# Will this change to a Trainium2 kernel pass its check?

The kernel runs 3 model parts in a row (gte, moonl, ernie) on the 8 cores of one Trainium2 chip. It is written with Tile and Bass and kept as a source tree under src/, which a build step joins into one file. The check builds it, runs it in the instruction-level simulator with the race detector on, and compares the outputs with a reference. The source before the change passes.

## The change

~~~diff
--- a/src/common/attention.py
+++ b/src/common/attention.py
@@ -3,7 +3,7 @@
     pe, s = k.nc.tensor, k.s
     def score(n):
         if n >= a.slots:
-            pe.wait_ge(s.dg, a.m0 + n - a.slots + 1)
+            pe.wait_ge(s.rd, a.m0 + n - a.slots + 1)
         a.scores(n).then_inc(s.sm, 1)
     def mix(h, i):
         if i == 0 and h >= 2:
@@ -28,6 +28,14 @@
             if i:
                 mix(h, i - 1)
         mix(h, a.t - 1)
+def pool(k, a):
+    pool, s = k.nc.gpsimd, k.s
+    for n in range(a.tiles[-1][-1] + 1):
+        rows = a.bank_m(n).shape[0]
+        if rows < 128:
+            pool.wait_ge(s.dg, a.m0 + n)
+        pool.wait_ge(s.rd, a.m0 + n + 1)
+        pool.tensor_scalar(a.diag[:rows, n, :rows], k.c.id[:rows, :rows], a.mx[:rows, n : n + 1], -1.0, op0=ALU.mult, op1=ALU.mult).then_inc(s.dg, 1)
 def act(k, a):
     act, s = k.nc.scalar, k.s
     def normal(h):
@@ -50,8 +58,6 @@
         rows = ps.shape[0]
         dve.wait_ge(s.sm, a.m0 + n + 1)
         dve.tensor_reduce(a.mx[:rows, n : n + 1], ps, axis=AX.X, op=ALU.max).then_inc(s.rd, 1)
-        dve.wait_ge(s.rd, a.m0 + n + 1)
-        dve.tensor_scalar(a.diag[:rows, n, :rows], k.c.id[:rows, :rows], a.mx[:rows, n : n + 1], -1.0, op0=ALU.mult, op1=ALU.mult).then_inc(s.dg, 1)
     def normal(h):
         dve.wait_ge(s.ls, 2 * (a.h0 + h) + 2)
         for out, mixed, recip in a.normal(h):
--- a/src/common/consts.py
+++ b/src/common/consts.py
@@ -9,7 +9,7 @@
 PLAN = stack(
     CONST, CONST_END,
     ("id_f", (P, P), F32), ("id", (P, P), BF), ("ones", (P, P), BF), ("mask_f", (P, P), F32), ("mask", (P, P), BF), ("swap_f", (P, P), F32),
-    ("b_rows", (2, 192), BF), ("qkb", (P, 4), F32), ("pick", (P, 2), F32), ("par_rows", (NROWS, P), BF), ("par", (P, NROWS), F32), ("ecs_rows", (1, 128), BF), ("ecs_rep", (1, 2, 64, 2), BF), ("ecs", (P, 2), F32), ("eps", (P, 2), F32), ("zero", (P, 512), BF),
+    ("b_rows", (2, 256), BF), ("qkb", (P, 4), F32), ("pick", (P, 2), F32), ("par_rows", (NROWS, P), BF), ("par", (P, NROWS), F32), ("ecs_rows", (1, 128), BF), ("ecs_rep", (1, 2, 64, 2), BF), ("ecs", (P, 2), F32), ("eps", (P, 2), F32), ("zero", (P, 256), BF),
 )
 def tables(nc):
     r, i = np.divmod(np.arange(P), 16)
@@ -27,11 +27,12 @@
 def act_loads(k):
     nc, c, ins, s = k.nc, k.c, k.ins, k.s
     nc.scalar.dma_start(c.id_f[:], k.tables["id_f"][:, :]).then_inc(s.boot, 16)
+    nc.scalar.wait_ge(s.ones, 1)
     for j, n in enumerate("qk"):
-        row, bias = c.b_rows[j : j + 1, :], ins[f"gte_b_{n}"][:].unsqueeze(0)
-        pair = "o (%s d) -> o x h d"
-        nc.scalar.dma_start(row[:, 0:128].rearrange(pair % "x h", h=2, x=2), bias[:, 0:128].rearrange(pair % "h x", h=2, x=2)).then_inc(s.par_in, 16)
-        nc.scalar.dma_start(row[:, 128:192], bias[:, 128:192]).then_inc(s.par_in, 16)
+        rows = c.b_rows[j : j + 1, :].rearrange("o (b x h d) -> o b x h d", b=2, x=2, h=2)
+        bias = ins[f"gte_b_{n}"][:].unsqueeze(0).rearrange("o (h x d) -> o x h d", h=3, x=2)
+        nc.scalar.dma_start(rows[:, 0], bias[:, :, 0:2]).then_inc(s.par_in, 16)
+        nc.scalar.dma_start(rows[:, 1, :, 0], bias[:, :, 2]).then_inc(s.par_in, 16)
 def pool_loads(k):
     c, ins, s = k.c, k.ins, k.s
     moves = [(c.par_rows[row : row + n, :], ins[name][:].rearrange("(t p) -> t p", p=P)) for name, (row, n) in ROWS.items()]
@@ -42,6 +43,7 @@
     assert len(moves) == PARAMS
 def pool(k):
     nc, c, s = k.nc, k.c, k.s
+    nc.gpsimd.memset(c.b_rows[:], 0.0)
     nc.gpsimd.memset(c.zero[:], 0.0)
     nc.gpsimd.memset(c.eps[:, 0:1], 1e-5)
     nc.gpsimd.memset(c.eps[:, 1:2], 1e-6)
--- a/src/gte/attn.py
+++ b/src/gte/attn.py
@@ -1,29 +1,26 @@
 from types import SimpleNamespace
 from src.common import attention, exchange
 from src.gte.config import SCALE, TILES
-DIAG = (((0, 0, 0, 128), (128, 1, 0, 128), (256, 2, 0, 64)), ((0, 2, 64, 64), (64, 3, 0, 128), (192, 4, 0, 128)), ((0, 5, 0, 128), (128, 6, 0, 128), (256, 7, 0, 64)))
 def describe(k):
     nc, g = k.nc, k.g
+    diag = g.diag[:].rearrange("p n q -> p (n q)")
     def queries(h):
-        return g.qB[:] if h == 2 else g.qm[:, 320 * h : 320 * h + 320]
+        return g.q[:, 1, :] if h == 2 else g.qm[:, 320 * h : 320 * h + 320]
     def keys(h):
-        return g.kB if h == 2 else g.kA
+        return g.kk[:, h // 2]
     def bank_m(n):
         return k.bank.f32(2 * (n % 2), 640, rows=(0, 64 if n == 7 else 128))
     def bank_t(h, i):
         return k.bank.f32(4 + (5 * h + i) % 2, 320)
     def scores(n):
-        q = g.qm[:, 128 * n : 128 * n + 128] if n < 5 else g.qB[:, 128 * (n - 5) : min(320, 128 * (n - 4))]
+        q = g.qm[:, 128 * n : 128 * n + 128] if n < 5 else g.q[:, 1, 128 * (n - 5) : min(320, 128 * (n - 4))]
         for cols in (slice(0, 512), slice(512, 640)):
             last = nc.tensor.matmul(bank_m(n)[:, cols], q, keys(n // 5 * 2)[:, cols], start=True, stop=True)
         return last
     def scores_t(h, i):
         st = bank_t(h, i)
         nc.tensor.matmul(st, keys(h)[:, 128 * i : 128 * i + 128], queries(h), start=True, stop=False)
-        for j, (first, n, row, rows) in enumerate(DIAG[h]):
-            on = slice(row, row + rows)
-            last = nc.tensor.matmul(st[:, first : first + rows], k.c.ones[on, :], g.diag[on, n, on], start=False, stop=j == 2)
-        return last
+        return nc.tensor.matmul(st, k.c.ones[:], diag[:, 320 * h : 320 * h + 320], start=False, stop=True)
     def bank_v(h):
         return k.bank.f32(6 + h % 2, 320)
     def values(h, i):
@@ -41,7 +38,7 @@
     return SimpleNamespace(tiles=TILES, t=5, slots=2, m0=0, t0=0, h0=0, scores=scores, scores_t=scores_t, values=values, bank_m=bank_m, bank_t=bank_t,
                            weights=lambda h, i: g.pT[:, h % 2, i, :], scale=SCALE, mx=g.mx, diag=g.diag, sums=sums, normal=normal)
 def pe(k, a):
-    k.nc.tensor.wait_ge(k.s.rp, 30)
+    k.nc.tensor.wait_ge(k.s.rp, 15)
     k.nc.tensor.wait_ge(k.s.vv, 3)
     k.nc.tensor.wait_ge(k.s.ones, 2)
     attention.pe(k, a)
--- a/src/gte/loads.py
+++ b/src/gte/loads.py
@@ -4,12 +4,10 @@
 def inputs(k):
     g, ins = k.g, k.ins
     x = ins["gte_x"][:, :].rearrange("(k p) d -> p k d", p=128)
-    out = [load(f"x{tile}", g.x[:, tile, :], x[:, tile, :]) for tile in ORDER]
-    for j, n in enumerate(("cos", "sin")):
-        out.append(load(n, g.cs[:, j], ins[f"gte_{n}"][:, :].rearrange("(k p) d -> p k d", p=128)))
-    for n in "kqv":
-        out.append(load(f"w{n}", getattr(g, f"w{n}")[:], ins[f"gte_w_{n}"][:, :].rearrange("(p t) n -> p t n", p=128)))
-    return out + [load("bv", g.bv[:], ins["gte_b_v"][:].partition_broadcast(128))]
+    x = [load(f"x{tile}", g.x[:, tile, :], x[:, tile, :]) for tile in ORDER]
+    cs = [load(n, g.cs[:, j], ins[f"gte_{n}"][:, :].rearrange("(k p) d -> p k d", p=128)) for j, n in enumerate(("cos", "sin"))]
+    w = [load(f"w{n}", getattr(g, f"w{n}")[:], ins[f"gte_w_{n}"][:, :].rearrange("(p t) n -> p t n", p=128)) for n in "kqv"]
+    return x[:1] + cs + x[1:2] + w[:1] + x[2:] + w[1:] + [load("bv", g.bv[:], ins["gte_b_v"][:].unsqueeze(0))]
 def own(k):
     g, x = k.g, k.ins["gte_x"][:, :].rearrange("(j r) d -> r j d", r=8)[bass.ds(k.pid, 1)]
     return [load("xo", g.xo[0:64, :], x[:, 16:80, :].squeeze(0)), load("xo", g.xo[64:80, :], x[:, 0:16, :].squeeze(0))]
--- a/src/gte/plan.py
+++ b/src/gte/plan.py
@@ -7,11 +7,11 @@
 IN = stack(
     W2, W3,
     ("x", (P, 5, 768), BF), ("cs", (P, 2, 5, 32), BF), ("cs4", (P, 5, 2, 128), BF), ("wq", (P, 6, 192), BF), ("wk", (P, 6, 192), BF), ("wv", (P, 6, 192), BF),
-    ("wqh", (P, 6, 128), BF), ("wkh", (P, 6, 128), BF), ("bv", (P, 192), BF), ("xT", (P, 6, 640), BF), ("cosT", (P, 640), BF), ("sinT", (P, 640), BF),
+    ("wqh", (P, 6, 2, 128), BF), ("wkh", (P, 6, 2, 128), BF), ("bv", (1, 192), BF), ("xT", (P, 6, 640), BF),
 )
 ATT = stack(
     ACTS, ACTS_END,
-    ("mixA", (P, 320), BF), ("mixB", (P, 320), BF), ("rawA", (P, 960), BF), ("rawB", (64, 960), BF), ("qA", (P, 320), BF), ("qm", (P, 640), BF), ("qB", (64, 320), BF), ("kA", (P, 640), BF), ("kB", (64, 640), BF), ("t", (P, 4, 320), BF),
+    ("mixA", (P, 320), BF), ("mixB", (P, 320), BF), ("cosT", (P, 640), BF), ("sinT", (P, 640), BF), ("raw", (P, 3, 2, 320), BF), ("q", (P, 2, 320), BF), ("qm", (P, 640), BF), ("kk", (P, 2, 640), BF), ("t", (P, 2, 2, 320), BF),
     ("v", (P, 5, 320), BF), ("pT", (P, 2, 5, 320), BF), ("diag", (P, 8, 128), BF), ("mx", (P, 8), F32), ("rc", (P, 2, 320), F32),
 )
 ACT = stack(
--- a/src/gte/qkv.py
+++ b/src/gte/qkv.py
@@ -1,10 +1,10 @@
 from concourse import bass
-from src.common.isa import ACT, ALU
+from src.common.isa import ACT, ALU, spread
 from src.common.stream import landed
 BANKS = ((4, 5), (6, 7), (0, 1))
 VBANKS = ((2, (0, 1)), (3, (2, 3)), (4, (4,)))
 def block_bank(k, b, part):
-    return k.bank.f32(BANKS[b][part], 320, rows=(0, 64 if part else 128))
+    return k.bank.f32(BANKS[b][part], 320)
 def v_bank(k, i):
     bank, tiles = VBANKS[i]
     return k.bank.f32(bank, 192 * len(tiles)).rearrange("p (t n) -> p t n", n=192)
@@ -15,79 +15,77 @@
         if b == 0:
             pe.wait_ge(s.xt_d, 2)
             pe.wait_ge(s.xt_a, 1)
-            pe.wait_ge(s.wh, 2)
+            pe.wait_ge(s.wh, 4)
             pe.wait_ge(s.par, 1)
         elif b == 1:
             pe.wait_ge(s.xt_a, 2)
             pe.wait_ge(s.xt_d, 3)
         else:
-            pe.wait_ge(s.wh, 4)
+            pe.wait_ge(s.wh, 8)
         cols = bass.ds(mine * 320, 320) if b == 2 else slice(320 * b, 320 * b + 320)
-        for part, w in enumerate((g.wqh, g.wq) if b == 2 else (g.wkh, g.wk)):
+        w = g.wqh if b == 2 else g.wkh
+        for part in range(2):
             for t in range(6):
-                last = pe.matmul(block_bank(k, b, part), w[:, t, 128:192] if part else w[:, t, :], g.xT[:, t, cols], start=t == 0, stop=t == 5)
+                last = pe.matmul(block_bank(k, b, part), w[:, t, part, :], g.xT[:, t, cols], start=t == 0, stop=t == 5)
             last.then_inc(s.qk, 1)
     landed(k, pe, "wv")
+    landed(k, pe, "bv")
     pe.wait_ge(s.tab, 2)
     for i, (_, tiles) in enumerate(VBANKS):
         if i == 2:
             pe.wait_ge(s.raw, 1)
         for j, tile in enumerate(tiles):
+            pe.matmul(v_bank(k, i)[:, j], k.c.ones[0:1, :], g.bv[:], start=True, stop=False)
             for t in range(6):
-                last = pe.matmul(v_bank(k, i)[:, j], g.xT[:, t, tile * 128 : tile * 128 + 128], g.wv[:, t, :], start=t == 0, stop=t == 5)
+                last = pe.matmul(v_bank(k, i)[:, j], g.xT[:, t, tile * 128 : tile * 128 + 128], g.wv[:, t, :], start=False, stop=t == 5)
         last.then_inc(s.vp, 1)
 def act(k):
     act, g, s = k.nc.scalar, k.g, k.s
     act.wait_ge(s.par, 1)
     for b in range(3):
-        j = 0 if b == 2 else 1
-        for part, (raw, bias) in enumerate(((g.rawA, k.c.qkb[:, j : j + 1]), (g.rawB, k.c.qkb[0:64, 2 + j : 3 + j]))):
+        for part in range(2):
             act.wait_ge(s.qk, 2 * b + part + 1)
-            act.activation(raw[:, 320 * b : 320 * b + 320], block_bank(k, b, part), ACT.Identity, bias=bias).then_inc(s.raw, 1)
-def rotate(k, b, out_a, out_b, cols):
+            j = 2 * part + (b < 2)
+            act.activation(g.raw[:, b, part, :], block_bank(k, b, part), ACT.Identity, bias=k.c.qkb[:, j : j + 1]).then_inc(s.raw, 1)
+    act.wait_ge(s.ones, 2)
+    for i, (_, tiles) in enumerate(VBANKS):
+        act.wait_ge(s.vp, i + 1)
+        out = g.v[:, tiles[0] : tiles[-1] + 1, :].rearrange("p t (h d) -> p t h d", d=64)[:, :, 0::2]
+        act.copy(out, v_bank(k, i).rearrange("p t (h d) -> p t h d", h=3)).then_inc(s.vv, 1)
+def rotate(k, b, out, cols):
     dve, g, s = k.nc.vector, k.g, k.s
-    a, bb = g.rawA[:, 320 * b : 320 * b + 320], g.rawB[:, 320 * b : 320 * b + 320]
-    t = [g.t[:, j] for j in range(4)]
-    mul = lambda out, x, y: dve.tensor_tensor(out, x, y, op=ALU.mult).then_inc(s.rp, 1)
-    if b:
-        dve.wait_ge(s.rp, 9 * b)
-    dve.wait_ge(s.raw, 2 * b + 1)
-    mul(t[0], a, g.cosT[:, cols])
-    mul(t[1][0:64], a[64:128], g.sinT[64:128, cols])
-    mul(t[1][64:128], a[0:64], g.sinT[0:64, cols])
+    both = lambda ap: spread(ap, 1, 2)
+    dve.wait_ge(s.rp, 4 * b)
     dve.wait_ge(s.raw, 2 * b + 2)
-    mul(t[2][0:64], bb, g.cosT[0:64, cols])
-    dve.wait_ge(s.rp, 9 * b + 3)
-    dve.tensor_tensor(out_a, t[0], t[1], op=ALU.add).then_inc(s.rp, 1)
-    mul(t[3][0:32], bb[32:64], g.sinT[32:64, cols])
-    mul(t[3][32:64], bb[0:32], g.sinT[0:32, cols])
-    dve.wait_ge(s.rp, 9 * b + 7)
-    dve.tensor_tensor(out_b[0:32], t[2][0:32], t[3][0:32], op=ALU.subtract).then_inc(s.rp, 1)
-    dve.tensor_tensor(out_b[32:64], t[2][32:64], t[3][32:64], op=ALU.add).then_inc(s.rp, 1)
+    x = g.raw[:, b]
+    dve.tensor_tensor(g.t[:, 1][0:64], x[64:128], both(g.sinT[64:128, cols]), op=ALU.mult).then_inc(s.rp, 1)
+    dve.tensor_tensor(g.t[:, 1][64:128], x[0:64], both(g.sinT[0:64, cols]), op=ALU.mult).then_inc(s.rp, 1)
+    dve.tensor_tensor(g.t[:, 0], x, both(g.cosT[:, cols]), op=ALU.mult).then_inc(s.rp, 1)
+    dve.wait_ge(s.rp, 4 * b + 3)
+    dve.tensor_tensor(out, g.t[:, 0], g.t[:, 1], op=ALU.add).then_inc(s.rp, 1)
 def dve(k):
     dve, g, s = k.nc.vector, k.g, k.s
     dve.wait_ge(s.tab, 2)
     for b in range(2):
         cols = slice(320 * b, 320 * b + 320)
-        rotate(k, b, g.kA[:, cols], g.kB[:, cols], cols)
-    rotate(k, 2, g.qA[:], g.qB[:], bass.ds(k.pid_dve % 2 * 320, 320))
-    dve.wait_ge(s.rp, 27)
+        rotate(k, b, g.kk[:, :, cols], cols)
+    rotate(k, 2, g.q[:], bass.ds(k.pid_dve % 2 * 320, 320))
+    dve.wait_ge(s.rp, 12)
     for j, (out, cols) in enumerate(((slice(0, 320), slice(0, 320)), (slice(320, 384), slice(256, 320)), (slice(384, 640), slice(0, 256)))):
-        dve.tensor_scalar(g.qm[:, out], g.qA[:, cols], k.c.pick[:, min(j, 1) : min(j, 1) + 1], None, op0=ALU.mult).then_inc(s.rp, 1)
-    landed(k, dve, "bv")
-    for i, (_, tiles) in enumerate(VBANKS):
-        dve.wait_ge(s.vp, i + 1)
-        heads = lambda ap: ap.rearrange("p t (h d) -> p t h d", h=3)
-        out = g.v[:, tiles[0] : tiles[-1] + 1, :]
-        out = out.rearrange("p t (h d) -> p t h d", d=64)[:, :, 0::2]
-        bias = g.bv[:].rearrange("p (h d) -> p h d", h=3).unsqueeze(1).to_broadcast([128, len(tiles), 3, 64])
-        dve.tensor_tensor(out, heads(v_bank(k, i)), bias, op=ALU.add).then_inc(s.vv, 1)
+        dve.tensor_scalar(g.qm[:, out], g.q[:, 0, cols], k.c.pick[:, min(j, 1) : min(j, 1) + 1], None, op0=ALU.mult).then_inc(s.rp, 1)
 def pool(k):
     pool, g, s = k.nc.gpsimd, k.g, k.s
     for dst, src, name in ((g.wkh, g.wk, "wk"), (g.wqh, g.wq, "wq")):
+        rows = dst[:].rearrange("p t b (x h d) -> p t b x h d", x=2, h=2)
+        cols = src[:].rearrange("p t (h x d) -> p t h x d", h=3, x=2)
         landed(k, pool, name)
         for x in range(2):
-            half = src[:, :, 0:128].rearrange("p t (h x d) -> p t x h d", h=2, x=2)[:, :, x]
-            pool.tensor_copy(dst[:].rearrange("p t (x h d) -> p t x h d", x=2, h=2)[:, :, x], half).then_inc(s.wh, 1)
+            pool.tensor_copy(rows[:, :, 0, x], cols[:, :, 0:2, x]).then_inc(s.wh, 1)
+            pool.tensor_copy(rows[:, :, 1, x, 0], cols[:, :, 2, x]).then_inc(s.wh, 1)
     pool.memset(g.v[:].rearrange("p t (h d) -> p t h d", d=64)[:, :, 1::2], 1.0).then_inc(s.ones, 1)
+def pool_zeros(k):
+    g = k.g
+    for w in (g.wkh, g.wqh):
+        k.nc.gpsimd.memset(w[:].rearrange("p t b (x h d) -> p t b x h d", x=2, h=2)[:, :, 1, :, 1], 0.0)
+    k.nc.gpsimd.memset(g.diag[:, 7, :], 0.0)
 
--- a/src/gte/turn.py
+++ b/src/gte/turn.py
@@ -29,8 +29,9 @@
             last = pe.transpose(x_bank(k, n)[:, t, :], g.x[:, tile, t::6], k.c.id[:])
         last.then_inc(s.xp, 1)
     pe.wait_ge(s.par_in, 64)
-    pe.transpose(k.bank.bf(4, 2), k.c.b_rows[:, 0:128], k.c.id[:2, :2])
-    pe.transpose(k.bank.bf(4, 2, rows=(0, 64), at=2), k.c.b_rows[:, 128:192], k.c.id[:2, :2]).then_inc(s.csp, 1)
+    for part in range(2):
+        last = pe.transpose(k.bank.bf(4, 2, at=2 * part), k.c.b_rows[:, 128 * part : 128 * part + 128], k.c.id[:2, :2])
+    last.then_inc(s.csp, 1)
     pe.wait_ge(s.cs4, 3)
     for j in range(2):
         for tile in range(5):
@@ -61,8 +62,7 @@
     for n in (0, 2):
         evacuate(k, nc.vector.tensor_copy, nc.vector, n, s.xt_d)
     nc.vector.wait_ge(s.csp, 1)
-    nc.vector.tensor_copy(c.qkb[:, 0:2], k.bank.bf(4, 2))
-    nc.vector.tensor_copy(c.qkb[0:64, 2:4], k.bank.bf(4, 2, rows=(0, 64), at=2)).then_inc(s.par, 1)
+    nc.vector.tensor_copy(c.qkb[:], k.bank.bf(4, 4)).then_inc(s.par, 1)
     evacuate(k, nc.vector.tensor_copy, nc.vector, 4, s.xt_d)
     table(k, nc.vector.tensor_copy, nc.vector, 0, k.g.cosT)
 def act(k):
--- a/src/moonl/attn.py
+++ b/src/moonl/attn.py
@@ -18,9 +18,8 @@
         st = bank_t(h, b)
         nc.tensor.matmul(st, m.mk[:, h, 128 * b : 128 * b + 128], m.mq[:, h, 128 * b :], start=True, stop=False)
         nc.tensor.matmul(st[:, 0:128], k.c.mask[:], k.c.id[:], start=False, stop=False)
-        for qb in range(b, BLOCKS):
-            last = nc.tensor.matmul(st[:, 128 * (qb - b) : 128 * (qb - b) + 128], k.c.ones[:], m.mdiag[:, 4 * h + qb, :], start=False, stop=qb == BLOCKS - 1)
-        return last
+        diag = m.mdiag[:, 4 * h + b : 4 * h + 4].rearrange("p n q -> p (n q)")
+        return nc.tensor.matmul(st, k.c.ones[:], diag, start=False, stop=True)
     def bank_v(h):
         return k.bank.f32(6 + h, 512)
     def weights(h, b):
--- a/src/schedule.py
+++ b/src/schedule.py
@@ -28,9 +28,9 @@
 from src.moonl import rows as m_rows
 def loads(k):
     s, gate = k.s, stream.gate
-    land = [(k.g.land0, 12, 80), (k.m.land1, 16, 64)]
-    clear = [stream.load("land", dst[:].rearrange("p r n -> p (r n)").rearrange("p (x n) -> p x n", n=512),
-                         k.c.zero[:rows].unsqueeze(1).to_broadcast([rows, n, 512])) for dst, n, rows in land]
+    land = [(k.g.land0, 24, 80), (k.m.land1, 32, 64)]
+    clear = [stream.load("land", dst[:].rearrange("p r n -> p (r n)").rearrange("p (x n) -> p x n", n=256),
+                         k.c.zero[:rows].unsqueeze(1).to_broadcast([rows, n, 256])) for dst, n, rows in land]
     items = g_loads.own(k) + m_loads.queries(k) + [gate(s.ones, 1)] + clear
     items += [gate(s.nm, 3)] + g_loads.up_w(k)
     items += [gate(s.no, 1)] + g_loads.down_w(k) + m_loads.latent(k) + m_loads.out_w(k)[:4]
@@ -55,9 +55,11 @@
 def pool(k):
     nc, s = k.nc, k.s
     consts.pool(k)
+    g_qkv.pool_zeros(k)
     consts.pool_loads(k)
     g_turn.pool(k)
     g_qkv.pool(k)
+    attention.pool(k, k.ga)
     g_attn.pool(k)
     g_oproj.pool(k)
     m_inp.pool(k)
@@ -68,6 +70,7 @@
     m_proj.pool(k)
     m_lift.pool(k)
     g_rows.pool(k)
+    attention.pool(k, k.ma)
     e_mlp.clear(k)
     m_attn.pool(k)
     m_oproj.pool(k)
~~~

## Review

The change moves the diagonal writes to the Pool engine and rearranges several tiles. Question: in which order does src/schedule.py run the Pool and PE parts, and where would the two attention Pool parts stand?

~~~text
$ cat -n src/schedule.py | sed -n '28,107p'
28	from src.moonl import rows as m_rows
29	def loads(k):
30	    s, gate = k.s, stream.gate
31	    land = [(k.g.land0, 12, 80), (k.m.land1, 16, 64)]
32	    clear = [stream.load("land", dst[:].rearrange("p r n -> p (r n)").rearrange("p (x n) -> p x n", n=512),
33	                         k.c.zero[:rows].unsqueeze(1).to_broadcast([rows, n, 512])) for dst, n, rows in land]
34	    items = g_loads.own(k) + m_loads.queries(k) + [gate(s.ones, 1)] + clear
35	    items += [gate(s.nm, 3)] + g_loads.up_w(k)
36	    items += [gate(s.no, 1)] + g_loads.down_w(k) + m_loads.latent(k) + m_loads.out_w(k)[:4]
37	    items += [gate(s.pt, 1), gate(s.up, 4)] + m_loads.out_w(k)[4:] + m_loads.gate_w(k)
38	    items += [gate(s.rq, 6), gate(s.qx, 1)] + m_loads.up_w(k)[:5]
39	    items += [gate(s.nm, 5)] + m_loads.up_w(k)[5:]
40	    items += [gate(s.no, 5)] + m_loads.down_w(k) + e_loads.keys(k)
41	    items += [gate(s.pt, 2)] + e_loads.proj(k) + e_loads.values(k) + e_loads.out_w(k) + e_loads.mlp_w(k)
42	    return items
43	def sp(k):
44	    nc, s = k.nc, k.s
45	    first = g_loads.inputs(k) + g_loads.out_w(k) + g_loads.gate_w(k)
46	    stream.issue(k, first, window=sems.RING)
47	    k.pid = nc.sync.partition_id()
48	    rest = loads(k)
49	    k.at = stream.places(first + rest)
50	    stream.issue(k, rest, len(first))
51	    for arrived, n, done in ((s.l0, 2, s.done0), (s.l1, 4, s.done1)):
52	        nc.sync.wait_ge(s.rw, n)
53	        nc.sync.wait_ge(arrived, FIRST_GOT)
54	        nc.sync.nop().then_inc(done, 1)
55	def pool(k):
56	    nc, s = k.nc, k.s
57	    consts.pool(k)
58	    consts.pool_loads(k)
59	    g_turn.pool(k)
60	    g_qkv.pool(k)
61	    g_attn.pool(k)
62	    g_oproj.pool(k)
63	    m_inp.pool(k)
64	    for t in range(8):
65	        m_reorder.pool(k, t)
66	    g_mlp.pool(k)
67	    stream.landed(k, nc.gpsimd, "land")
68	    m_proj.pool(k)
69	    m_lift.pool(k)
70	    g_rows.pool(k)
71	    e_mlp.clear(k)
72	    m_attn.pool(k)
73	    m_oproj.pool(k)
74	    m_mlp.pool(k)
75	    e_oproj.pool(k)
76	    m_rows.pool(k)
77	    e_mlp.pool(k)
78	    nc.gpsimd.wait_ge(s.sent, 18 * SENT)
79	def pe(k):
80	    k.pid_pe = k.nc.tensor.partition_id()
81	    g_turn.pe(k)
82	    g_qkv.pe(k)
83	    g_attn.pe(k, k.ga)
84	    g_turn.pe_own(k)
85	    params.pe(k)
86	    g_oproj.pe(k)
87	    g_mlp.pe(k)
88	    m_inp.pe(k)
89	    m_proj.pe(k)
90	    g_rows.pe(k)
91	    m_lift.pe(k)
92	    m_attn.pe(k, k.ma)
93	    m_oproj.pe(k)
94	    m_mlp.pe(k, lambda g: [e_keys.pe(k, n) for n in range(3 * g, 3 * g + 3)])
95	    e_qkv.pe(k)
96	    e_attn.pe(k)
97	    m_rows.pe(k)
98	    e_oproj.pe(k)
99	    e_mlp.pe(k)
100	    e_mlp.finish_pe(k)
101	def act(k):
102	    consts.act_loads(k)
103	    k.nc.scalar.preload_act_table_set("natural_log_exp_and_others")
104	    g_turn.act(k)
105	    g_qkv.act(k)
106	    attention.act(k, k.ga)
107	    g_turn.act_own(k)
~~~

src/schedule.py lines 55-78 give the Pool order: the new GTE loop would stand between g_qkv.pool and g_attn.pool, the new moonl loop between g_rows.pool and e_mlp.clear. Question: how are b_rows, ones and zero written and signalled in src/common/consts.py, and on which engines?

~~~text
$ cat -n src/common/consts.py | sed -n '1,75p'
1	import numpy as np
2	from src.common.arena import CONST, CONST_END, stack
3	from src.common.isa import BF, F32, P
4	BIG = -float(2**100)
5	ROWS = {"gte_g_a": (0, 6), "gte_b_a": (6, 6), "gte_g_m": (12, 6), "gte_b_m": (18, 6), "moonl_g_a": (24, 8), "moonl_g_m": (32, 8),
6	        "moonl_g_c": (40, 2), "ernie_g_a": (42, 8), "ernie_g_m": (50, 8)}
7	NROWS = 58
8	PARAMS = 13
9	PLAN = stack(
10	    CONST, CONST_END,
11	    ("id_f", (P, P), F32), ("id", (P, P), BF), ("ones", (P, P), BF), ("mask_f", (P, P), F32), ("mask", (P, P), BF), ("swap_f", (P, P), F32),
12	    ("b_rows", (2, 192), BF), ("qkb", (P, 4), F32), ("pick", (P, 2), F32), ("par_rows", (NROWS, P), BF), ("par", (P, NROWS), F32), ("ecs_rows", (1, 128), BF), ("ecs_rep", (1, 2, 64, 2), BF), ("ecs", (P, 2), F32), ("eps", (P, 2), F32), ("zero", (P, 512), BF),
13	)
14	def tables(nc):
15	    r, i = np.divmod(np.arange(P), 16)
16	    token = 8 * i + r
17	    mask = np.where(token[:, None] >= token[None, :], 0.0, BIG).astype(np.float32)
18	    swap = np.zeros((P, P), np.float32)
19	    even = np.arange(0, P, 2)
20	    swap[even + 1, even] = -1.0
21	    swap[even, even + 1] = 1.0
22	    return {"id_f": nc.inline_tensor(np.eye(P, dtype=np.float32), "id_tab"), "mask_f": nc.inline_tensor(mask, "mask_tab"),
23	            "swap_f": nc.inline_tensor(swap, "swap_tab")}
24	def col(k, name):
25	    row, n = ROWS[name]
26	    return k.c.par[:, row : row + n]
27	def act_loads(k):
28	    nc, c, ins, s = k.nc, k.c, k.ins, k.s
29	    nc.scalar.dma_start(c.id_f[:], k.tables["id_f"][:, :]).then_inc(s.boot, 16)
30	    for j, n in enumerate("qk"):
31	        row, bias = c.b_rows[j : j + 1, :], ins[f"gte_b_{n}"][:].unsqueeze(0)
32	        pair = "o (%s d) -> o x h d"
33	        nc.scalar.dma_start(row[:, 0:128].rearrange(pair % "x h", h=2, x=2), bias[:, 0:128].rearrange(pair % "h x", h=2, x=2)).then_inc(s.par_in, 16)
34	        nc.scalar.dma_start(row[:, 128:192], bias[:, 128:192]).then_inc(s.par_in, 16)
35	def pool_loads(k):
36	    c, ins, s = k.c, k.ins, k.s
37	    moves = [(c.par_rows[row : row + n, :], ins[name][:].rearrange("(t p) -> t p", p=P)) for name, (row, n) in ROWS.items()]
38	    moves += [(c.ecs_rows[:, 64 * j : 64 * j + 64], ins[f"ernie_{n}"][:, :]) for j, n in enumerate(("cos", "sin"))]
39	    moves += [(getattr(c, n)[:], k.tables[n][:, :]) for n in ("mask_f", "swap_f")]
40	    for dst, src in moves:
41	        k.nc.gpsimd.dma_start(dst, src).then_inc(s.prm, 16)
42	    assert len(moves) == PARAMS
43	def pool(k):
44	    nc, c, s = k.nc, k.c, k.s
45	    nc.gpsimd.memset(c.zero[:], 0.0)
46	    nc.gpsimd.memset(c.eps[:, 0:1], 1e-5)
47	    nc.gpsimd.memset(c.eps[:, 1:2], 1e-6)
48	    nc.gpsimd.memset(c.ones[:], 1.0).then_inc(s.ones, 1)
~~~

src/common/consts.py line 48 shows the ones tile and semaphore ones written last on gpsimd, after zero and eps, and line 12 holds the tiles the change resizes. Question: which waits and increments of rd, dg and sm does src/common/attention.py hold, and does scores_t wait for each diagonal?

~~~text
$ cat -n src/common/attention.py | sed -n '1,80p'
1	from src.common.isa import ACT, ALU, AX
2	def pe(k, a):
3	    pe, s = k.nc.tensor, k.s
4	    def score(n):
5	        if n >= a.slots:
6	            pe.wait_ge(s.dg, a.m0 + n - a.slots + 1)
7	        a.scores(n).then_inc(s.sm, 1)
8	    def mix(h, i):
9	        if i == 0 and h >= 2:
10	            pe.wait_ge(s.nm, a.h0 + h - 1)
11	        pe.wait_ge(s.p, a.t0 + a.t * h + i + 1)
12	        last = a.values(h, i)
13	        if i == a.t - 1:
14	            last.then_inc(s.pv, 1)
15	    for n in a.tiles[0]:
16	        score(n)
17	    for h, tiles in enumerate(a.tiles):
18	        ahead = a.tiles[h + 1] if h + 1 < len(a.tiles) else ()
19	        for i in range(a.t):
20	            n = a.t * h + i
21	            if n >= 2:
22	                pe.wait_ge(s.p, a.t0 + n - 1)
23	            if i == 0:
24	                pe.wait_ge(s.dg, a.m0 + tiles[-1] + 1)
25	            a.scores_t(h, i).then_inc(s.st, 1)
26	            if i < len(ahead):
27	                score(ahead[i])
28	            if i:
29	                mix(h, i - 1)
30	        mix(h, a.t - 1)
31	def act(k, a):
32	    act, s = k.nc.scalar, k.s
33	    def normal(h):
34	        sums, recip = a.sums(h)
35	        act.wait_ge(s.pv, a.h0 + h + 1)
36	        act.activation(recip, sums, ACT.Ln).then_inc(s.ls, 1)
37	        act.wait_ge(s.ls, 2 * (a.h0 + h) + 1)
38	        act.activation(recip, recip, ACT.Exp, scale=-1.0).then_inc(s.ls, 1)
39	    for h in range(len(a.tiles)):
40	        for i in range(a.t):
41	            act.wait_ge(s.st, a.t0 + a.t * h + i + 1)
42	            act.activation(a.weights(h, i), a.bank_t(h, i), ACT.Exp, scale=a.scale).then_inc(s.p, 1)
43	            if h and i == 1:
44	                normal(h - 1)
45	    normal(len(a.tiles) - 1)
46	def dve(k, a):
47	    dve, s = k.nc.vector, k.s
48	    def maxima(n):
49	        ps = a.bank_m(n)
50	        rows = ps.shape[0]
51	        dve.wait_ge(s.sm, a.m0 + n + 1)
52	        dve.tensor_reduce(a.mx[:rows, n : n + 1], ps, axis=AX.X, op=ALU.max).then_inc(s.rd, 1)
53	        dve.wait_ge(s.rd, a.m0 + n + 1)
54	        dve.tensor_scalar(a.diag[:rows, n, :rows], k.c.id[:rows, :rows], a.mx[:rows, n : n + 1], -1.0, op0=ALU.mult, op1=ALU.mult).then_inc(s.dg, 1)
55	    def normal(h):
56	        dve.wait_ge(s.ls, 2 * (a.h0 + h) + 2)
57	        for out, mixed, recip in a.normal(h):
58	            last = dve.tensor_tensor(out, mixed, recip, op=ALU.mult)
59	        last.then_inc(s.nm, 1)
60	    for h, tiles in enumerate(a.tiles):
61	        for n in tiles:
62	            maxima(n)
63	        if h >= 2:
64	            normal(h - 2)
65	    for h in range(max(0, len(a.tiles) - 2), len(a.tiles)):
66	        normal(h)
~~~

src/common/consts.py also puts the b_rows loads on the scalar queue at lines 30-34. Question: over the whole of src/, which lines touch the semaphores rp, vv, wh, rd, dg, tab or ones, and does another phase increment one of them?

~~~text
$ grep -rnE '\bs\.(rp|vv|wh|rd|dg|tab|ones|raw|qk)\b' src
src/gte/turn.py:42:    pe.wait_ge(s.dg, 8)
src/gte/turn.py:53:    last.then_inc(k.s.tab, 1)
src/gte/attn.py:44:    k.nc.tensor.wait_ge(k.s.rp, 30)
src/gte/attn.py:45:    k.nc.tensor.wait_ge(k.s.vv, 3)
src/gte/attn.py:46:    k.nc.tensor.wait_ge(k.s.ones, 2)
src/gte/qkv.py:18:            pe.wait_ge(s.wh, 2)
src/gte/qkv.py:24:            pe.wait_ge(s.wh, 4)
src/gte/qkv.py:29:            last.then_inc(s.qk, 1)
src/gte/qkv.py:31:    pe.wait_ge(s.tab, 2)
src/gte/qkv.py:34:            pe.wait_ge(s.raw, 1)
src/gte/qkv.py:45:            act.wait_ge(s.qk, 2 * b + part + 1)
src/gte/qkv.py:46:            act.activation(raw[:, 320 * b : 320 * b + 320], block_bank(k, b, part), ACT.Identity, bias=bias).then_inc(s.raw, 1)
src/gte/qkv.py:51:    mul = lambda out, x, y: dve.tensor_tensor(out, x, y, op=ALU.mult).then_inc(s.rp, 1)
src/gte/qkv.py:53:        dve.wait_ge(s.rp, 9 * b)
src/gte/qkv.py:54:    dve.wait_ge(s.raw, 2 * b + 1)
src/gte/qkv.py:58:    dve.wait_ge(s.raw, 2 * b + 2)
src/gte/qkv.py:60:    dve.wait_ge(s.rp, 9 * b + 3)
src/gte/qkv.py:61:    dve.tensor_tensor(out_a, t[0], t[1], op=ALU.add).then_inc(s.rp, 1)
src/gte/qkv.py:64:    dve.wait_ge(s.rp, 9 * b + 7)
src/gte/qkv.py:65:    dve.tensor_tensor(out_b[0:32], t[2][0:32], t[3][0:32], op=ALU.subtract).then_inc(s.rp, 1)
src/gte/qkv.py:66:    dve.tensor_tensor(out_b[32:64], t[2][32:64], t[3][32:64], op=ALU.add).then_inc(s.rp, 1)
src/gte/qkv.py:69:    dve.wait_ge(s.tab, 2)
src/gte/qkv.py:74:    dve.wait_ge(s.rp, 27)
src/gte/qkv.py:76:        dve.tensor_scalar(g.qm[:, out], g.qA[:, cols], k.c.pick[:, min(j, 1) : min(j, 1) + 1], None, op0=ALU.mult).then_inc(s.rp, 1)
src/gte/qkv.py:84:        dve.tensor_tensor(out, heads(v_bank(k, i)), bias, op=ALU.add).then_inc(s.vv, 1)
src/gte/qkv.py:91:            pool.tensor_copy(dst[:].rearrange("p t (x h d) -> p t x h d", x=2, h=2)[:, :, x], half).then_inc(s.wh, 1)
src/gte/qkv.py:92:    pool.memset(g.v[:].rearrange("p t (h d) -> p t h d", d=64)[:, :, 1::2], 1.0).then_inc(s.ones, 1)
src/ernie/mlp.py:41:    k.nc.gpsimd.memset(k.e.x2A[:, 1:8, :], 0.0).then_inc(k.s.ones, 1)
src/ernie/mlp.py:42:    k.nc.gpsimd.memset(k.e.parts[:, 1:8, :], 0.0).then_inc(k.s.ones, 1)
src/ernie/mlp.py:43:    k.nc.gpsimd.wait_ge(k.s.ones, 5)
src/moonl/proj.py:26:    last.then_inc(s.qk, 1)
src/moonl/proj.py:38:    last.then_inc(s.qk, 1)
src/moonl/proj.py:49:    act.wait_ge(s.qk, 8)
src/moonl/proj.py:61:    dve.wait_ge(s.qk, 7)
src/moonl/attn.py:43:    pe.wait_ge(s.vv, 4)
src/moonl/attn.py:44:    pe.wait_ge(s.ones, 3)
src/moonl/lift.py:36:    dve.tensor_copy(m.mv[:].rearrange("p b (x e) -> p b x e", e=64)[:, :, 0::2], k.bank.f32(2, 512).rearrange("p (b h e) -> p b h e", b=4, h=2)).then_inc(s.vv, 1)
src/moonl/lift.py:39:    pool.memset(m.mv[:, :, 64:128], 1.0).then_inc(s.ones, 1)
src/moonl/lift.py:40:    pool.wait_ge(s.ones, 3)
src/moonl/oproj.py:13:    pe.wait_ge(s.dg, 16)
(48 lines in all)
~~~

The tiles moved by the change lie in the stacks IN, ATT and CONST. Question: which offsets bound these stacks, and which other stacks and views in src/ use the same named addresses?

~~~text
$ grep -rnE 'ACTS|ACTS_END|W[0-9]\b|CONST_END|= stack\(|def stack|LAND|assert' src
src/gte/plan.py:1:from src.common.arena import ACTS, ACTS_END, KB, LAND, W0, W1, W2, W3, stack
src/gte/plan.py:3:KEEP = stack(LAND, LAND + 16 * KB, ("land0", (80, 8, 768), BF), ("recvA", (P, 320), BF), ("recvB", (P, 320), BF), ("xo", (80, 768), BF), ("xoT", (P, 6, 80), BF))
src/gte/plan.py:4:MLP = stack(W0, W1, ("wg", (P, 6, 1536), BF), ("wu", (P, 6, 1536), BF))
src/gte/plan.py:5:WO = stack(W1, W2, ("woA", (P, 4, 768), BF), ("woB", (P, 4, 768), BF))
src/gte/plan.py:6:WD = stack(W3 - 18 * KB, W3, ("wd", (P, 12, 768), BF))
src/gte/plan.py:7:IN = stack(
src/gte/plan.py:8:    W2, W3,
src/gte/plan.py:12:ATT = stack(
src/gte/plan.py:13:    ACTS, ACTS_END,
src/gte/plan.py:17:ACT = stack(
src/gte/plan.py:18:    ACTS + 1280, ACTS_END,
src/ernie/plan.py:1:from src.common.arena import ACTS_END, END, KB, W0, W1, W3, stack
src/ernie/plan.py:6:CACHE = stack(W3, END, ("kc", (P, 6, 11, 128), BF), ("vc", (P, 6, 11, 128), BF))
src/ernie/plan.py:7:TURNED = stack(moonl.ACT_END, ACTS_END, ("kT", (P, 66, 128), BF))
src/ernie/plan.py:8:PROJ = {**stack(W1, W1 + 16 * KB, ("ewq", (P, 8, 1024), BF)), **stack(W1 + 38 * KB, W3, ("ewk", (P, 8, 128), BF), ("ewv", (P, 8, 128), BF))}
src/ernie/plan.py:9:MLP = stack(W0, W1, ("ewo", (P, 8, 1024), BF), ("ewg", (P, 8, 384), BF), ("ewu", (P, 8, 384), BF), ("ewd", (P, 3, 1024), BF))
src/ernie/plan.py:10:ACTS = stack(
src/ernie/plan.py:18:PLAN = {**KEEP, **CACHE, **TURNED, **PROJ, **MLP, **ACTS}
src/moonl/plan.py:1:from src.common.arena import ACTS, ACTS_END, END, KB, LAND, LAND_END, W0, W1, W2, W3, stack
src/moonl/plan.py:3:KEEP = stack(LAND + 16 * KB, LAND_END, ("land1", (64, 8, 1024), BF), ("latA", (P, 8, 2, 64), BF), ("krA", (96, 8, 64), BF), ("qA", (96, 8, 128), BF))
src/moonl/plan.py:4:MLP = stack(W0, W1, ("mwg", (P, 8, 1408), BF), ("mwu", (P, 8, 1408), BF))
src/moonl/plan.py:5:OUT = stack(W1, W3, ("mwo", (P, 8, 1024), BF), ("mwd", (P, 11, 1024), BF))
src/moonl/plan.py:6:IN = stack(W3, END, ("wq9", (P, 9, 12, 128), BF), ("wkv", (P, 8, 288), BF), ("lift", (P, 2, 2, 128), BF), ("tab", (64, 2, 16), BF), ("tab8", (64, 2, 8, 16), BF))
src/moonl/plan.py:7:ATT = stack(
src/moonl/plan.py:8:    ACTS + 1280 + 960 + 1536, ACTS_END,
src/moonl/plan.py:14:BASE = ACTS + 1280 + 960 + 1536
src/moonl/plan.py:15:ACT = stack(
src/moonl/plan.py:16:    BASE, ACTS_END,
src/common/arena.py:4:CONST, CONST_END = 16 * KB, 21 * KB
src/common/arena.py:5:LAND, LAND_END = 21 * KB, 58 * KB
src/common/arena.py:6:ACTS, ACTS_END = 58 * KB, 97 * KB
src/common/arena.py:7:W0, W1, W2, W3, END = 97 * KB, 142 * KB, 154 * KB, 186 * KB, 223 * KB + 512
src/common/arena.py:11:def stack(start, end, *items):
src/common/arena.py:19:    assert at <= end, (items[0][0], at, end)
src/common/consts.py:2:from src.common.arena import CONST, CONST_END, stack
src/common/consts.py:9:PLAN = stack(
src/common/consts.py:10:    CONST, CONST_END,
src/common/consts.py:42:    assert len(moves) == PARAMS
src/common/exchange.py:22:            assert mask.bit_count() == FIRST_BITS[r], (arm.logical, mask)
src/build.py:87:            assert isinstance(n.ctx, ast.Load) and n.lineno == n.end_lineno, f"{at}: not supported"
~~~

The listing of src/common/attention.py shows rd, dg and sm touched there; the grep adds dg waits at turn.py 42 and moonl/oproj.py 13. Open hazards: stack overlap, zeroed weight and diagonal bytes, wait_ge with value 0 in rotate, Pool order around attention, load order, and consumers of vv, rp, ones. Question: which tiles lie with ATT and IN in src/gte/plan.py?

~~~text
$ cat -n src/gte/plan.py | sed -n '1,30p'
1	from src.common.arena import ACTS, ACTS_END, KB, LAND, W0, W1, W2, W3, stack
2	from src.common.isa import BF, F32, P
3	KEEP = stack(LAND, LAND + 16 * KB, ("land0", (80, 8, 768), BF), ("recvA", (P, 320), BF), ("recvB", (P, 320), BF), ("xo", (80, 768), BF), ("xoT", (P, 6, 80), BF))
4	MLP = stack(W0, W1, ("wg", (P, 6, 1536), BF), ("wu", (P, 6, 1536), BF))
5	WO = stack(W1, W2, ("woA", (P, 4, 768), BF), ("woB", (P, 4, 768), BF))
6	WD = stack(W3 - 18 * KB, W3, ("wd", (P, 12, 768), BF))
7	IN = stack(
8	    W2, W3,
9	    ("x", (P, 5, 768), BF), ("cs", (P, 2, 5, 32), BF), ("cs4", (P, 5, 2, 128), BF), ("wq", (P, 6, 192), BF), ("wk", (P, 6, 192), BF), ("wv", (P, 6, 192), BF),
10	    ("wqh", (P, 6, 128), BF), ("wkh", (P, 6, 128), BF), ("bv", (P, 192), BF), ("xT", (P, 6, 640), BF), ("cosT", (P, 640), BF), ("sinT", (P, 640), BF),
11	)
12	ATT = stack(
13	    ACTS, ACTS_END,
14	    ("mixA", (P, 320), BF), ("mixB", (P, 320), BF), ("rawA", (P, 960), BF), ("rawB", (64, 960), BF), ("qA", (P, 320), BF), ("qm", (P, 640), BF), ("qB", (64, 320), BF), ("kA", (P, 640), BF), ("kB", (64, 640), BF), ("t", (P, 4, 320), BF),
15	    ("v", (P, 5, 320), BF), ("pT", (P, 2, 5, 320), BF), ("diag", (P, 8, 128), BF), ("mx", (P, 8), F32), ("rc", (P, 2, 320), F32),
16	)
17	ACT = stack(
18	    ACTS + 1280, ACTS_END,
19	    ("y0T", (P, 6, 80), BF), ("rows", (80, 768), BF), ("zb", (P, 6, 80), BF), ("z", (P, 6, 80), F32), ("c", (P, 6, 80), F32), ("xg", (P, 6, 80), F32), ("sq", (P, 6, 80), BF),
20	    ("rs", (P, 80), F32), ("x1", (P, 6, 80), F32), ("x1T", (P, 2, 6, 80), BF), ("act", (P, 2, 480), F32), ("hid", (P, 12, 160), BF), ("part", (P, 480), BF),
21	    ("recv", (P, 480), BF), ("u", (P, 480), F32),
22	)
23	PLAN = {**KEEP, **MLP, **WO, **WD, **IN, **ATT, **ACT}
~~~

src/common/arena.py puts ACTS at 58 to 97 KB and W2 to W3 at 154 to 186 KB. Question: where do the table transposes, the bias transposes and the identity copy of src/gte/turn.py stand, and on what do they wait?

~~~text
$ cat -n src/gte/turn.py | sed -n '1,80p'
1	from src.common.isa import ALU, spread
2	from src.common.stream import landed
3	from src.gte.loads import ORDER
4	def pieces(tile):
5	    t = (128 * tile - 128) % 640
6	    out, row = [], 0
7	    while row < 128:
8	        n = min(128 - row, 320 - (t + row) % 320)
9	        out.append((row, n, (t + row) // 320, (t + row) % 320 // 8))
10	        row += n
11	    return out
12	def place(engine_copy, dst, src, tile):
13	    for row, n, half, j in pieces(tile):
14	        out = dst[:, :, 320 * half : 320 * half + 320].rearrange("p t (r j) -> p t r j", r=8)[..., j : j + n // 8]
15	        last = engine_copy(out, src[:, :, row : row + n].rearrange("p t (j r) -> p t r j", r=8))
16	    return last
17	def x_bank(k, n):
18	    return k.bank.bf(n % 2, 768).rearrange("p (t n) -> p t n", t=6)
19	def table_bank(k, j):
20	    return k.bank.bf(2 + j, 640)
21	def pe(k):
22	    pe, g, s = k.nc.tensor, k.g, k.s
23	    pe.wait_ge(s.boot, 17)
24	    for n, tile in enumerate(ORDER):
25	        landed(k, pe, f"x{tile}")
26	        if n >= 2:
27	            pe.wait_ge(s.xt_a if n % 2 else s.xt_d, n // 2)
28	        for t in range(6):
29	            last = pe.transpose(x_bank(k, n)[:, t, :], g.x[:, tile, t::6], k.c.id[:])
30	        last.then_inc(s.xp, 1)
31	    pe.wait_ge(s.par_in, 64)
32	    pe.transpose(k.bank.bf(4, 2), k.c.b_rows[:, 0:128], k.c.id[:2, :2])
33	    pe.transpose(k.bank.bf(4, 2, rows=(0, 64), at=2), k.c.b_rows[:, 128:192], k.c.id[:2, :2]).then_inc(s.csp, 1)
34	    pe.wait_ge(s.cs4, 3)
35	    for j in range(2):
36	        for tile in range(5):
37	            last = pe.transpose(table_bank(k, j)[:, 128 * tile : 128 * tile + 128], g.cs4[:, tile, j, :], k.c.id[:])
38	        last.then_inc(s.csp, 1)
39	def pe_own(k):
40	    pe, g, s = k.nc.tensor, k.g, k.s
41	    landed(k, pe, "xo")
42	    pe.wait_ge(s.dg, 8)
43	    for t in range(6):
44	        last = pe.transpose(k.bank.bf(1, 480)[:, 80 * t : 80 * t + 80], g.xo[:, t * 128 : t * 128 + 128], k.c.id[:80, :80])
45	    last.then_inc(s.own, 1)
46	def evacuate(k, engine_copy, engine, n, sem):
47	    engine.wait_ge(k.s.xp, n + 1)
48	    place(engine_copy, k.g.xT[:], x_bank(k, n), ORDER[n]).then_inc(sem, 1)
49	def table(k, engine_copy, engine, j, dst):
50	    engine.wait_ge(k.s.csp, j + 2)
51	    for tile in range(5):
52	        last = place(engine_copy, dst[:].unsqueeze(1), table_bank(k, j)[:, 128 * tile : 128 * tile + 128].unsqueeze(1), tile)
53	    last.then_inc(k.s.tab, 1)
54	def dve(k):
55	    nc, c, s = k.nc, k.c, k.s
56	    nc.vector.wait_ge(s.boot, 16)
57	    nc.vector.tensor_copy(c.id[:], c.id_f[:]).then_inc(s.boot, 1)
58	    for j in range(2):
59	        for q in range(4):
60	            nc.vector.memset(c.pick[32 * q : 32 * q + 32, j : j + 1], float(q % 2 == j))
61	    for n in (0, 2):
62	        evacuate(k, nc.vector.tensor_copy, nc.vector, n, s.xt_d)
63	    nc.vector.wait_ge(s.csp, 1)
64	    nc.vector.tensor_copy(c.qkb[:, 0:2], k.bank.bf(4, 2))
65	    nc.vector.tensor_copy(c.qkb[0:64, 2:4], k.bank.bf(4, 2, rows=(0, 64), at=2)).then_inc(s.par, 1)
66	    evacuate(k, nc.vector.tensor_copy, nc.vector, 4, s.xt_d)
67	    table(k, nc.vector.tensor_copy, nc.vector, 0, k.g.cosT)
68	def act(k):
69	    nc, s = k.nc, k.s
70	    for n in (1, 3):
71	        evacuate(k, nc.scalar.copy, nc.scalar, n, s.xt_a)
72	    table(k, nc.scalar.copy, nc.scalar, 1, k.g.sinT)
73	def act_own(k):
74	    k.nc.scalar.wait_ge(k.s.own, 1)
75	    k.nc.scalar.copy(k.g.xoT[:].rearrange("p t n -> p (t n)"), k.bank.bf(1, 480)).then_inc(k.s.own, 1)
76	def pool(k):
77	    nc, g, s = k.nc, k.g, k.s
78	    rows = lambda j: g.cs4[:, :, j].rearrange("p t (h d) -> p t h d", h=4)
79	    landed(k, nc.gpsimd, "cos")
80	    nc.gpsimd.tensor_copy(rows(0), spread(g.cs[:, 0], 2, 4)).then_inc(s.cs4, 1)
~~~

The change reorders the first loads and replaces the clear from the zero tile. Question: how does src/common/stream.py assign queues and semaphores to loads, and what does landed wait for?

~~~text
$ cat -n src/common/stream.py | sed -n '1,70p'
1	from src.common.sems import RING
2	WINDOW = 4
3	def load(name, dst, src):
4	    return (name, dst, src)
5	def gate(sem, count):
6	    return (None, sem, count)
7	def places(items):
8	    at = {}
9	    for i, (name, _, _) in enumerate(x for x in items if x[0]):
10	        at.setdefault(name, []).append(i)
11	    return at
12	def issue(k, items, i=0, window=WINDOW):
13	    sp, ring = k.nc.sync, k.s.ring
14	    for name, a, b in items:
15	        if name is None:
16	            sp.wait_ge(a, b)
17	            continue
18	        for j in (i - RING, i - window):
19	            if j >= 0 and (j == i - window or window < RING):
20	                sp.wait_ge(ring[j % RING], 16 * (j // RING + 1))
21	        sp.dma_start(a, b).then_inc(ring[i % RING], 16)
22	        i += 1
23	def landed(k, engine, name):
24	    for i in k.at[name][-RING:]:
25	        engine.wait_ge(k.s.ring[i % RING], 16 * (i // RING + 1))
26	def rows(name, dst, src, tiles, step):
27	    view = src[:, :].rearrange("(t p) n -> p t n", p=128)
28	    return [load(name, dst[:, t : min(t + step, tiles)], view[:, t : min(t + step, tiles)]) for t in range(0, tiles, step)]
~~~

The change drops the guard of b around a wait and adds spread with a size-2 axis. Question: what do src/common/isa.py lines define, above all spread?

~~~text
$ grep -rnE . src/common/isa.py
1:from concourse import mybir
2:BF, F32 = mybir.dt.bfloat16, mybir.dt.float32
3:ALU, ACT, AX = mybir.AluOpType, mybir.ActivationFunctionType, mybir.AxisListType
4:P = 128
5:def cast(ap, inner):
6:    return ap.unsqueeze(len(ap.shape)).to_broadcast([*ap.shape, inner])
7:def spread(ap, at, count):
8:    shape = list(ap.shape)
9:    return ap.unsqueeze(at).to_broadcast([*shape[:at], count, *shape[at:]])
~~~

In turn.py bank 4 holds both bias pairs and par gates it; rotate needs 3 of 4 rp steps, 3 x 4 + 3 = 15 matches the new PE wait; ring indices follow the list. Question: where do the ACT and DVE parts in src/schedule.py put g_rows and m_attn, as g_rows.pool now precedes the moonl diagonals?

~~~text
$ cat -n src/schedule.py | sed -n '101,165p'
101	def act(k):
102	    consts.act_loads(k)
103	    k.nc.scalar.preload_act_table_set("natural_log_exp_and_others")
104	    g_turn.act(k)
105	    g_qkv.act(k)
106	    attention.act(k, k.ga)
107	    g_turn.act_own(k)
108	    g_oproj.act(k)
109	    g_mlp.act(k)
110	    m_inp.act(k)
111	    m_proj.act(k)
112	    m_lift.act(k)
113	    attention.act(k, k.ma)
114	    m_oproj.act(k)
115	    m_mlp.act(k, lambda g: [e_keys.take(k, n) for n in range(3 * g, 3 * g + 3) if n % 2])
116	    e_qkv.act(k)
117	    e_attn.act(k)
118	    e_oproj.act(k)
119	    e_mlp.act(k)
120	def dve(k):
121	    k.pid_dve = k.nc.vector.partition_id()
122	    g_turn.dve(k)
123	    g_qkv.dve(k)
124	    attention.dve(k, k.ga)
125	    params.dve(k)
126	    g_oproj.dve(k)
127	    g_mlp.dve(k, lambda g: [m_reorder.dve(k, t) for t in (2 * g, 2 * g + 1)])
128	    m_inp.dve(k)
129	    m_proj.dve(k)
130	    g_rows.dve(k)
131	    m_lift.dve(k)
132	    attention.dve(k, k.ma)
133	    m_oproj.dve(k)
134	    m_mlp.dve(k, lambda g: [e_keys.take(k, n) for n in range(3 * g, 3 * g + 3) if n % 2 == 0])
135	    e_qkv.dve(k)
136	    e_attn.dve(k)
137	    m_rows.dve(k)
138	    e_oproj.dve(k)
139	    e_mlp.dve(k)
140	    e_mlp.finish_dve(k)
141	def run(tc, ins, outs):
142	    nc = tc.nc
143	    k = SimpleNamespace(tc=tc, nc=nc, ins=ins, outs=outs, s=sems.make(tc), bank=arena.Banks(nc), tables=consts.tables(nc))
144	    k.c, k.g, k.m, k.e = (arena.place(nc, p) for p in (consts.PLAN, g_plan.PLAN, m_plan.PLAN, e_plan.PLAN))
145	    k.ga, k.ma = g_attn.describe(k), m_attn.describe(k)
146	    with tc.tile_critical(name="layers"):
147	        for program in (sp, pool, pe, act, dve):
148	            program(k)
149	    out = outs[0][:, :].rearrange("(j r) d -> j r d", r=8)
150	    nc.sync.dma_start(out[16:80], k.g.land0[0:64])
151	    nc.sync.dma_start(out[0:16], k.g.land0[64:80])
152	    nc.sync.dma_start(outs[1][:, :].rearrange("(i r) d -> i r d", r=8), k.m.land1[:])
153	    nc.sync.dma_start(outs[2][:, :], k.e.erows[:])
~~~

The rotate guard of b is gone, so one wait asks for 0, and the dynamic column slice is now broadcast. Question: what do the Pool functions of the files in src/gte and the Pool wait inside src/gte/rows.py look like?

~~~text
$ grep -rnE 'rows\.py:|def pool|def clear|gpsimd.*wait|pool\.(wait|tensor|mem)|exchange\.|\bpool, ' src/gte
src/gte/turn.py:76:def pool(k):
src/gte/mlp.py:45:def pool(k):
src/gte/mlp.py:47:    k.nc.gpsimd.wait_ge(s.pt, 1)
src/gte/mlp.py:48:    exchange.to_partner(k, g.recv[:], g.part[:], s.xp1)
src/gte/attn.py:48:def pool(k):
src/gte/attn.py:51:    k.nc.gpsimd.wait_ge(s.nm, 2)
src/gte/attn.py:52:    exchange.to_all(k, g.recvA[:], g.mixA[:], s.xa, "rearrange", pattern, n=40)
src/gte/attn.py:53:    k.nc.gpsimd.wait_ge(s.nm, 3)
src/gte/attn.py:54:    exchange.to_all(k, g.recvB[64:128, :], g.mixB[64:128, :], s.xb, "rearrange", pattern, n=40)
src/gte/rows.py:14:def pool(k):
src/gte/rows.py:15:    k.nc.gpsimd.wait_ge(k.s.rw, 1)
src/gte/rows.py:16:    exchange.to_first(k, [k.g.land0[:, r, :] for r in range(8)], k.g.rows[:], k.s.l0)
src/gte/qkv.py:85:def pool(k):
src/gte/qkv.py:86:    pool, g, s = k.nc.gpsimd, k.g, k.s
src/gte/qkv.py:88:        landed(k, pool, name)
src/gte/qkv.py:91:            pool.tensor_copy(dst[:].rearrange("p t (x h d) -> p t x h d", x=2, h=2)[:, :, x], half).then_inc(s.wh, 1)
src/gte/qkv.py:92:    pool.memset(g.v[:].rearrange("p t (h d) -> p t h d", d=64)[:, :, 1::2], 1.0).then_inc(s.ones, 1)
src/gte/oproj.py:31:def pool(k):
src/gte/oproj.py:34:    k.nc.gpsimd.wait_ge(s.no, 1)
src/gte/oproj.py:35:    exchange.to_partner(k, g.x1T[:, 1], g.x1T[:, 0], s.xx1)
~~~

The src/gte grep shows the GTE Pool parts only. Question for src/moonl: what slots and m0 does the moonl attention use?

~~~text
$ grep -rnE 'stack\(|\("|BASE|ACT_END|SimpleNamespace|m0=|mdiag|TILES|gpsimd|pool\.' src/moonl
src/moonl/proj.py:18:    pr = k.bank.f32(3, 256).rearrange("p (j n) -> p j n", j=4)
src/moonl/proj.py:19:    pn = k.bank.f32(2, 512).rearrange("p (j n) -> p j n", j=8)
src/moonl/proj.py:50:    act.copy(m.qn[:].rearrange("p j n -> p (j n)"), k.bank.f32(2, 512)).then_inc(s.qx, 1)
src/moonl/proj.py:59:    pl = k.bank.bf(6, 128).rearrange("p (t n) -> p t n", t=2)
src/moonl/proj.py:63:    halves = k.bank.f32(3, 256).rearrange("p (h x n) -> p h x n", h=2, x=2)
src/moonl/proj.py:67:    pool, m, s = k.nc.gpsimd, k.m, k.s
src/moonl/proj.py:68:    pool.wait_ge(s.sent, 4 * SENT)
src/moonl/proj.py:69:    pool.wait_ge(s.lx, 1)
src/moonl/proj.py:71:    pool.wait_ge(s.lz, 1)
src/moonl/proj.py:72:    exchange.to_all(k, m.latA[:].rearrange("p r t n -> p r (t n)"), m.latT[:].rearrange("p t n -> p (t n)"), s.xl, "repeat", "R p f -> S p R f")
src/moonl/proj.py:73:    pool.wait_ge(s.qx, 1)
src/moonl/proj.py:75:    pool.wait_ge(s.rq, 6)
src/moonl/proj.py:76:    exchange.to_all(k, m.qA[64:96], m.qr[:].rearrange("p x h n -> p x (h n)"), s.xr, "rearrange", "R (S d) x c -> S (x d) R c", d=16)
src/moonl/config.py:1:from types import SimpleNamespace
src/moonl/config.py:9:CFG = SimpleNamespace(KT=KT, TOK=TOK, FT=FT, GROUPS=GROUPS, FUNC=FUNC)
src/moonl/mlp.py:34:    dve.tensor_tensor(m.mu[:], m.x2[:].rearrange("p t n -> p (t n)"), m.mrecv[:], op=ALU.add).then_inc(s.su, 1)
src/moonl/mlp.py:37:    first = lambda ap: ap.rearrange("p (t n) -> p t n", t=8)[:, :, 0:3]
src/moonl/mlp.py:39:    dve.tensor_tensor(m.y1T[:].rearrange("p t n -> p (t n)"), k.bank.f32(5, 512), m.mu[:], op=ALU.add).then_inc(s.y1, 1)
src/moonl/mlp.py:41:    k.nc.gpsimd.wait_ge(k.s.pt, 2)
src/moonl/mlp.py:43:    k.nc.gpsimd.wait_ge(k.s.y3, 1)
src/moonl/attn.py:1:from types import SimpleNamespace
src/moonl/attn.py:22:            last = nc.tensor.matmul(st[:, 128 * (qb - b) : 128 * (qb - b) + 128], k.c.ones[:], m.mdiag[:, 4 * h + qb, :], start=False, stop=qb == BLOCKS - 1)
src/moonl/attn.py:35:        return [(m.mix[mix].rearrange("p r (b i) -> p b r i", b=4), blocks(bank_v(h)[mix, :]), blocks(m.mrc[mix, :]))]
src/moonl/attn.py:36:    return SimpleNamespace(tiles=((0, 1, 2, 3), (4, 5, 6, 7)), t=4, slots=4, m0=8, t0=15, h0=3, sums=sums, scores=scores, scores_t=scores_t, values=values, bank_m=bank_m, bank_t=bank_t,
src/moonl/attn.py:37:                           weights=weights, scale=SCALE, mx=m.mmx, diag=m.mdiag, normal=normal)
src/moonl/attn.py:48:    k.nc.gpsimd.wait_ge(k.s.sent, 9 * SENT)
src/moonl/attn.py:49:    k.nc.gpsimd.wait_ge(k.s.nm, 5)
src/moonl/attn.py:50:    exchange.to_all(k, m.mixR[:].rearrange("p r n -> p (r n)"), m.mix[:].rearrange("p r n -> p (r n)"), k.s.xm, "rearrange", "R p (S n) -> S p (R n)", n=64)
src/moonl/rows.py:15:    k.nc.gpsimd.wait_ge(k.s.rw, 3)
src/moonl/reorder.py:3:    return k.m.wq9[:, t + 1].rearrange("p j n -> p (j n)").rearrange("p (h r e) -> p h r e", h=2, r=8)
src/moonl/reorder.py:11:    out = m.wq9[:, t, 0:8].rearrange("p r (h e) -> p h r e", h=2)
src/moonl/reorder.py:14:    pool, m, s = k.nc.gpsimd, k.m, k.s
src/moonl/reorder.py:18:        pool.wait_ge(s.rod, t)
src/moonl/reorder.py:19:        pool.wait_ge(s.rop, 2 * t)
src/moonl/reorder.py:21:        out = m.wq9[:, t, 8 + 2 * h : 10 + 2 * h].rearrange("p x (r d) -> p x r d", r=8)
src/moonl/reorder.py:22:        pool.tensor_copy(out, source(k, t)[:, h, :, 64:96].rearrange("p r (x d) -> p x r d", x=2)).then_inc(s.rop, 1)
src/moonl/plan.py:3:KEEP = stack(LAND + 16 * KB, LAND_END, ("land1", (64, 8, 1024), BF), ("latA", (P, 8, 2, 64), BF), ("krA", (96, 8, 64), BF), ("qA", (96, 8, 128), BF))
src/moonl/plan.py:4:MLP = stack(W0, W1, ("mwg", (P, 8, 1408), BF), ("mwu", (P, 8, 1408), BF))
src/moonl/plan.py:5:OUT = stack(W1, W3, ("mwo", (P, 8, 1024), BF), ("mwd", (P, 11, 1024), BF))
src/moonl/plan.py:6:IN = stack(W3, END, ("wq9", (P, 9, 12, 128), BF), ("wkv", (P, 8, 288), BF), ("lift", (P, 2, 2, 128), BF), ("tab", (64, 2, 16), BF), ("tab8", (64, 2, 8, 16), BF))
(82 lines in all)
~~~

The rotate wait for 0 stays open. Also open: the moonl tile sizes, rw's incrementer and the bank code. Question: does the check accept the changed kernel?

## Verdict

1. Diagonals move from DVE to Pool. Formerly PE waited dg before reusing a score bank; now rd, incremented by the reduce that reads the bank (attention.py 52), suffices. Pool waits rd, increments dg; PE waits dg before scores_t (line 24). pe_own waits dg 8.
2. Pool order: in GTE the waits of g_turn.pool and g_qkv.pool now stand ahead of the diagonals. In moonl, g_rows.pool waits rw 1 (gte/rows.py 15); g_rows.dve precedes attention.dve, so a cycle is unlikely, though rw's incrementer was not read.
3. Memory: IN takes 32000 of 32768 bytes. ATT takes 29600 of 39936. GTE ACT overlaps ATT before and after; its writers were not read, likely ordered after attention.
4. Slot 7 of diag: Pool zeroes 128 columns; the write covers 64 rows and columns after dg 7. PE reads columns 0:64 on all rows: zeros below. Weight halves and b_rows are zeroed too; ACT waits ones 1 before its b_rows loads, and par_in 64 gates PE.
5. Counts: rp 3 x 4 + 3 = 15, wh 4 then 8, vv 3 before moonl's 4. Ring indices follow the list (stream.py 7-11).
6. Rotation signs match: upper sinT rows feed lower rows.
7. Heaviest open risk: wait_ge(s.rp, 0) at b = 0 and the broadcast of a dynamic slice; library acceptance unread, weighed as likely harmless.

Forecast: passes.

## The check

~~~text
tile_stack_gte_moonl_ernie.py: 42 modules, 1624 lines
Relative error of output 0 in the simulator: 3.659e-03
Relative error of output 1 in the simulator: 6.454e-03
Relative error of output 2 in the simulator: 8.099e-03
1 passed
~~~

## What the pass rests on

The check accepted the changed kernel, with three relative errors below 0.01, so the wait for 0 and the dynamic broadcast built and ran. Question: do the pages of docs/ say which report comes first, that of a read of unwritten bytes or that of a race?

~~~text
$ grep -rnE '[Uu]ninitiali[sz]ed|RaceCondition|race detector|conflicting with' docs
(library or docs, not printed)
~~~

The effect of a wait for 0 is answered by the pass alone. Question: does the changed src/common/attention.py hold the rd wait of Pool exactly once, directly before the diagonal write?

~~~text
$ cat -n src/common/attention.py | sed -n '28,62p'
28	            if i:
29	                mix(h, i - 1)
30	        mix(h, a.t - 1)
31	def pool(k, a):
32	    pool, s = k.nc.gpsimd, k.s
33	    for n in range(a.tiles[-1][-1] + 1):
34	        rows = a.bank_m(n).shape[0]
35	        if rows < 128:
36	            pool.wait_ge(s.dg, a.m0 + n)
37	        pool.wait_ge(s.rd, a.m0 + n + 1)
38	        pool.tensor_scalar(a.diag[:rows, n, :rows], k.c.id[:rows, :rows], a.mx[:rows, n : n + 1], -1.0, op0=ALU.mult, op1=ALU.mult).then_inc(s.dg, 1)
39	def act(k, a):
40	    act, s = k.nc.scalar, k.s
41	    def normal(h):
42	        sums, recip = a.sums(h)
43	        act.wait_ge(s.pv, a.h0 + h + 1)
44	        act.activation(recip, sums, ACT.Ln).then_inc(s.ls, 1)
45	        act.wait_ge(s.ls, 2 * (a.h0 + h) + 1)
46	        act.activation(recip, recip, ACT.Exp, scale=-1.0).then_inc(s.ls, 1)
47	    for h in range(len(a.tiles)):
48	        for i in range(a.t):
49	            act.wait_ge(s.st, a.t0 + a.t * h + i + 1)
50	            act.activation(a.weights(h, i), a.bank_t(h, i), ACT.Exp, scale=a.scale).then_inc(s.p, 1)
51	            if h and i == 1:
52	                normal(h - 1)
53	    normal(len(a.tiles) - 1)
54	def dve(k, a):
55	    dve, s = k.nc.vector, k.s
56	    def maxima(n):
57	        ps = a.bank_m(n)
58	        rows = ps.shape[0]
59	        dve.wait_ge(s.sm, a.m0 + n + 1)
60	        dve.tensor_reduce(a.mx[:rows, n : n + 1], ps, axis=AX.X, op=ALU.max).then_inc(s.rd, 1)
61	    def normal(h):
62	        dve.wait_ge(s.ls, 2 * (a.h0 + h) + 2)
~~~

Line 37 of src/common/attention.py is the single rd wait of the Pool loop and stands directly before the diagonal write; the docs lines did not settle which report comes first. Question: what does the check print when Pool forms diagonals without waiting for the DVE maxima?

Line 37 makes Pool wait until DVE has written column n of mx (line 60) before line 38 multiplies it into the diagonal. With the work split over two engines, nothing else orders that pair. Without the wait, Pool reaches the GTE loop right after its memset of v, likely long before the first reduce has run, so the read should find mx unwritten. If the bytes were already written, the race detector should still report the unordered pair.

~~~diff
--- a/src/common/attention.py
+++ b/src/common/attention.py
@@ -34,7 +34,6 @@
         rows = a.bank_m(n).shape[0]
         if rows < 128:
             pool.wait_ge(s.dg, a.m0 + n)
-        pool.wait_ge(s.rd, a.m0 + n + 1)
         pool.tensor_scalar(a.diag[:rows, n, :rows], k.c.id[:rows, :rows], a.mx[:rows, n : n + 1], -1.0, op0=ALU.mult, op1=ALU.mult).then_inc(s.dg, 1)
 def act(k, a):
     act, s = k.nc.scalar, k.s
~~~

Bad read: the run likely stops in the simulator with an uninitialized read of the GTE mx tile by Pool's tensor_scalar at attention.py line 37 of the patched file, rather than with a RaceCondition.

~~~text
tile_stack_gte_moonl_ernie.py: 42 modules, 1623 lines
E   concourse.bass_interp.WorkerRaceCondition: Worker process crashed during simulation: 1 (exit code 1), 2 (exit code 1), 3 (exit code 1), 4 (exit code 1), 5 (exit code 1), 6 (exit code 1), 7 (exit code 1), 8 (exit code 1)
E   Worker 1 raised bass_rust.RaceCondition: Single-core race (core 0)
E   READ(timed_kernel/id_95) without proper synchronization with prior op WRITE(timed_kernel/id_95) which is DVE instruction #1, but this READ is only synchronized with DVE instructions through #0.
E   Prior Instruction I-6093 : DVE TensorCopy wait:S[boot]>=16 out=[dt.bfloat16@timed_kernel/id_95_set:[[128, 128], [1, 128]]] in=[dt.float32@timed_kernel/id_f_94_set:[[128, 128], [1, 128]]]  update:S[boot]++1 layer=timed_kernel
E   Current Instruction I-624 :  PL TensorScalarPtr out=[dt.bfloat16@timed_kernel/diag_141_set:[[1024, 128], [1, 128]]] in=[dt.bfloat16@timed_kernel/id_95_set:[[128, 128], [1, 128]], dt.float32@timed_kernel/mx_142_set:[[8, 128], [1, 1]], -1] op0=AluOpType.mult reverse0=False op1=AluOpType.mult reverse1=False apply_transpose=False is_tensor_scalar_addr=False is_scalar_tensor_tensor=False is_tensor_tensor_scan=False negate_second_output=False  update:S[dg]++1 layer=timed_kernel
E   Prior WRITE AP: PhysicalAccessPattern(ap=[[128, 128], [1, 128]], offset=0, dtype=dt.bfloat16, dynamic_ap_info=None, memref='timed_kernel/id_95', memsetref='timed_kernel/id_95_set', shape_register=None, bass_ap=None)
E   Current READ AP: PhysicalAccessPattern(ap=[[128, 128], [1, 128]], offset=0, dtype=dt.bfloat16, dynamic_ap_info=None, memref='timed_kernel/id_95', memsetref='timed_kernel/id_95_set', shape_register=None, bass_ap=None)
E   Shadow view of prior WRITE:22
E   Shadow view of current READ:22
E   Prior Instruction Traceback:
E     File "test_sim_stack_gte_moonl_ernie.py", line 1161, in test_tile_stack_gte_moonl_ernie
E       _rtest()
E     File "test_sim_stack_gte_moonl_ernie.py", line 867, in test_tile_stack_gte_moonl_ernie
E       _ret = tile_stack_gte_moonl_ernie_kernel(tc, ins, outs)
E     File "src/main.py:6, in tile_stack_gte_moonl_ernie_kernel
E       schedule__run(tc, ins, outs)
E     File "src/schedule.py:151, in schedule__run
E       program(k)
E     File "src/schedule.py:125, in schedule__dve
E       gte_turn__dve(k)
E     File "src/gte/turn.py:58, in gte_turn__dve
E       nc.vector.tensor_copy(c.id[:], c.id_f[:]).then_inc(s.boot, 1)
E   Current Instruction Traceback:
E     File "test_sim_stack_gte_moonl_ernie.py", line 1161, in test_tile_stack_gte_moonl_ernie
E       _rtest()
E     File "test_sim_stack_gte_moonl_ernie.py", line 867, in test_tile_stack_gte_moonl_ernie
E       _ret = tile_stack_gte_moonl_ernie_kernel(tc, ins, outs)
E     File "src/main.py:6, in tile_stack_gte_moonl_ernie_kernel
E       schedule__run(tc, ins, outs)
E     File "src/schedule.py:151, in schedule__run
E       program(k)
E     File "src/schedule.py:62, in schedule__pool
E       common_attention__pool(k, k.ga)
E     File "src/common/attention.py:37, in common_attention__pool
E       pool.tensor_scalar(a.diag[:rows, n, :rows], k.c.id[:rows, :rows], a.mx[:rows, n : n + 1], -1.0, op0=common_isa__ALU.mult, op1=common_isa__ALU.mult).then_inc(s.dg, 1)
E   caused by RuntimeError: in instruction I-624: OpDebugInfo(OpDebugInfoData { op_name: None, tensorizer_id: None, filename: Some("tile_stack_gte_moonl_ernie.py"), lineno: Some(105), bass_funcname: Some("common_attention__pool"), kernel_name: Some("test_tile_stack_gte_moonl_ernie:timed_kernel"), 
E   (The other workers' errors are in this exception's `raised`, and on stderr.)
1 failed
~~~

## Why

In src/common/attention.py of the version that passed, Pool waits on rd before each tensor_scalar that writes diag, and DVE's tensor_reduce increments rd after writing that column of mx. With the wait removed, worker 1 raised a RaceCondition on tile id: Pool's read was not ordered after DVE's TensorCopy at src/gte/turn.py line 58. So the rd wait also carried the order for id; the run does not isolate its role for mx, nor the change's other parts.

The verdict was right, but the try's forecast expected an uninitialized read of mx and overlooked id, another DVE-written input of the same instruction.

The diagonal write stood behind a wait on rd both on DVE before the change and on Pool in the version that passed; the Pool version without that wait failed on id.

Read before the verdict: src/schedule.py:28-107, src/common/consts.py:1-75, src/common/attention.py:1-80, src/gte/plan.py:1-30, src/gte/turn.py:1-80, src/common/stream.py:1-70, src/schedule.py:101-165.
